# Will this change to a Trainium2 kernel pass its check?

The kernel runs 3 model parts in a row (granite350, mixerl, yuan) on the 8 cores of one Trainium2 chip. It is written with Tile and Bass and kept as a source tree under src/, which a build step joins into one file. The check builds it, runs it in the instruction-level simulator with the race detector on, and compares the outputs with a reference. The source before the change passes.

## The change

~~~diff
--- a/src/common/consts.py
+++ b/src/common/consts.py
@@ -5,9 +5,8 @@
         self.big = big
         self.ident = region("ident", [128, 128], BF, 2)
         self.ident32 = region("ident32", [128, 128], F32, 4)
-        self.tri = region("tri", [128, 128], BF, 2)
-        self.maskT = region("maskT", [128, 2, 128], BF, 2)
-        self.mask = region("mask", [128, 2, 128], BF, 2)
+        self.edge = region("edge", [128, 264], BF, 2)
+        self.ahead = region("ahead", [128, 256], BF, 2)
         self.half = region("half", [128, 1], F32, 4)
         self.zeros = region("zeros", [128, 256], BF, 2)
         self.raw = region("raw", [32, 128], BF, 2)
@@ -35,23 +34,11 @@
         p.mark(g.memset(self.half[:], -0.5))
         S.leave(p, self.ident, self.half)
         return ident
-    def build_mask(self, S, nc, pid):
-        p, g, big = S.pool, nc.gpsimd, self.big
-        g.memset(self.maskT[:, 0, :], 0.0)
-        p.settle(g.memset(self.tri[:], 0.0))
-        g.memset(self.maskT[:, 1, :], big)
-        p.settle(g.affine_select(out=self.tri[:], in_=self.tri[:], compare_op=ALU.is_ge, fill=big, base=0, pattern=[[1, 128]], channel_multiplier=-1))
-        own = self.tri[:].rearrange("p (i c) -> p c i", c=8)[:, bass.ds(pid, 1), :].broadcast_to((128, 4, 16))
-        for b in range(2):
-            mask = g.tensor_copy(self.maskT[:, b, 64 * b : 64 * b + 64].rearrange("p (g i) -> p g i", g=4), own)
-        return p.settle(mask)
-    def turn_masks(self, S, nc, bank, mask):
-        out = bank.bitcast(BF)[:, 0:256]
-        S.pe.wait(S.pool, mask)
-        for b in range(2):
-            last = nc.tensor.transpose(out[:, 128 * b : 128 * b + 128], self.maskT[:, b, :], self.ident[:])
-        S.dve.wait(S.pe, S.pe.mark(last))
-        return S.dve.mark(nc.vector.tensor_copy(self.mask[:].rearrange("p b t -> p (b t)"), out))
+    def build_ahead(self, S, nc, pid):
+        p, g, edge = S.pool, nc.gpsimd, self.edge[96:128]
+        p.settle(g.memset(edge, 0.0))
+        p.settle(g.affine_select(out=edge, in_=edge, compare_op=ALU.is_ge, fill=self.big, base=7, pattern=[[-1, 264]], channel_multiplier=8))
+        return p.settle(g.tensor_copy(self.ahead[96:128], self.edge[96:128, bass.ds(7 - pid, 256)]))
     def turn_rows(self, S, nc, bank):
         n = self.row_parts[-1][1]
         out = bank.bitcast(BF)[:, 0:n]
--- a/src/granite350/attention.py
+++ b/src/granite350/attention.py
@@ -3,11 +3,14 @@
 from src.granite350 import keys, probs, query, scores
 def run(S, nc, k):
     m, c, ar, st = k.g, k.consts, k.arena, k.attn
-    st.ready[0] = st.ready[1] = []
+    first, second, empty = keys.turn(S, nc, k, 0, 4)
+    st.ready[0], st.ready[1] = [first], [second]
+    warm.keep(S, nc, k, 6, 6)
     st.vx_ready = keys.values(S, nc, k)
     for t, zeros in zip(scores.ORDER, (0, 5, 3, 4)):
         scores.unit(S, nc, k, 0, t)
         warm.keep(S, nc, k, 6, zeros)
+    S.pe.wait(*empty)
     scores.rows(S, nc, k, 0)
     nothing = lambda: None
     for kv in range(4):
@@ -21,19 +24,19 @@
         ][kv]
         probs.head(S, nc, k, kv, between)
     nc.scalar.preload_act_table(ACT.Silu)
-    S.leave(S.pe, m.hT, k.stream.tiles["w_q1"], m.kall, m.kT, m.qT, m.mrow, m.vx, m.qr, m.mixN, c.ident, c.mask, c.maskT, c.zeros, *m.p)
+    S.leave(S.pe, m.hT, k.stream.tiles["w_q1"], m.kall, m.kT, m.kTp, m.qT, m.mrow, m.vx, m.qr, m.mixN, c.ident, c.zeros, *m.p)
     S.leave(S.act, m.kT, m.qT, *m.p)
-    S.leave(S.dve, m.kT, m.qT, m.mrow, m.mixN, m.mixT, m.small, m.rope_a, m.rope_b, k.cos, k.sin)
-    S.leave(S.pool, m.qr, m.rope_a, m.rope_b)
+    S.leave(S.dve, m.kT, m.kTp, m.qT, m.mrow, m.mixN, m.mixT, m.small, m.rope_a, m.rope_b, k.cos, k.sin)
+    S.leave(S.pool, m.kT, m.kTp, m.qr, m.rope_a, m.rope_b)
 def project(S, nc, k):
     st = k.attn
     st.bank_free[1], st.rotated = query.second(S, nc, k, 7)
 def turn(S, nc, k):
     st = k.attn
     S.pe.wait(S.dve, st.max_done[7])
-    marks = keys.turn(S, nc, k, 1, 0)
-    marks += [query.turn(S, nc, k, kv, kv, st.rotated) for kv in (2, 3)]
-    st.ready[2] = st.ready[3] = marks
+    first, second, empty = keys.turn(S, nc, k, 1, 0)
+    turned = [query.turn(S, nc, k, kv, kv, st.rotated) for kv in (2, 3)]
+    st.ready[2], st.ready[3] = [first, empty, *turned], [second]
 def flip(S, nc, k, kp):
     m, c, st = k.g, k.consts, k.attn
     S.pe.wait(S.dve, st.max_done[15])
--- a/src/granite350/front.py
+++ b/src/granite350/front.py
@@ -11,16 +11,26 @@
     m, c = k.g, k.consts
     ident = c.build(S, nc)
     zeros = S.dve.mark(nc.vector.memset(c.zeros[:], 0.0))
+    S.act.wait(S.dve, zeros)
+    plain = m.kTp[96:128].rearrange("p k b t -> p (k b t)").rearrange("p (n c) -> p n c", c=256)
+    S.act.mark(nc.scalar.copy(plain, c.zeros[96:128].unsqueeze(1).broadcast_to((32, 12, 256))))
+    S.leave(S.act, m.kTp, c.zeros)
     nc.vector.memset(m.vx[:, :, :, 64:65], 1.0)
-    nc.vector.memset(m.qT[64:128], 0.0)
-    S.dve.mark(nc.vector.memset(m.kT[64:128], 0.0))
-    S.leave(S.dve, c.zeros, m.vx, m.qT, m.kT)
+    nc.vector.memset(m.kT[64:96], 1.0)
+    nc.vector.memset(m.kTp[64:96], 1.0)
+    nc.vector.memset(m.qT[64:96], 0.0)
+    S.dve.wait(S.pool, ident)
+    rows = m.qT[96:128].rearrange("p k (t j) g i -> p (k t) (j g i)", j=2)
+    one = c.ident[96:128, 96:128].rearrange("p (j i) -> p j i", j=2).unsqueeze(2).broadcast_to((32, 2, 4, 16))
+    S.dve.settle(nc.vector.tensor_copy(rows[:, 0].rearrange("p (j g i) -> p j g i", j=2, g=4), one))
+    S.dve.mark(nc.vector.tensor_copy(rows[:, 1:16], rows[:, 0:1].broadcast_to((32, 15, 128))))
+    S.leave(S.dve, c.zeros, c.ident, m.vx, m.qT, m.kT, m.kTp)
     S.pe.wait(S.pool, ident)
     S.pe.wait(S.dve, zeros)
-    warm.beat(S, nc, k, 5, 18)
+    warm.beat(S, nc, k, 5, 22)
 def run(S, nc, k):
     m, c, ar = k.g, k.consts, k.arena
-    mask = c.build_mask(S, nc, k.pid_pool)
+    ahead = c.build_ahead(S, nc, k.pid_pool)
     S.dve.settle(nc.vector.tensor_copy(c.cols[:, 0:16], c.gains[0][:]))
     ss = norms.square_sum(S, nc, m.junk0[:], m.x[:], k.ss1)
     S.pool.wait(S.act, ss)
@@ -37,16 +47,18 @@
     for h in range(2):
         S.pe.wait(S.dve, flipped[h])
         done = accumulate(S, nc, ar.bank(2)[:, 0:256], [(m.hT[:, i, :], w[:, i, :]) for i in range(4 * h, 4 * h + 4)], first=h == 0, last=h == 1)
-    warm.keep(S, nc, k, 5, 20)
+    warm.keep(S, nc, k, 5, 8)
     S.dve.wait(S.pe, done)
     S.dve.wait(S.pool, r1)
     a, b = m.rope_a[:, 0:256], m.rope_b[:, 0:256]
     S.dve.settle(rope.products(nc, k, ar.bank(2)[:, 0:256], a, b))
     S.dve.mark(rope.combine(nc.vector, m.kr[:], a, b))
     S.leave(S.dve, m.kr)
-    c.turn_masks(S, nc, ar.bank(4), mask)
-    S.leave(S.pe, m.x, m.hT, w, c.ident, c.maskT, c.zeros, *ar.pairs[0:3])
-    S.leave(S.dve, m.hT, m.rope_a, m.rope_b, m.small, c.gains[0], c.cols, c.mask, k.cos, k.sin, *ar.pairs[0:3])
-    S.leave(S.act, m.x, m.junk0, m.small)
-    S.leave(S.pool, c.half, c.tri, c.maskT, m.small)
+    S.dve.wait(S.pool, ahead)
+    rows = m.kT[96:128].rearrange("p k (t b) n -> p (k t) (b n)", b=2)
+    S.dve.settle(nc.vector.tensor_copy(rows, c.ahead[96:128].unsqueeze(1).broadcast_to((32, 16, 256))))
+    S.leave(S.dve, m.kT, c.gains[0], c.cols)
+    S.leave(S.act, m.x, m.junk0)
+    S.leave(S.pool, c.half, c.edge, c.ahead)
+    S.leave(S.pe, m.x, w)
 
--- a/src/granite350/keys.py
+++ b/src/granite350/keys.py
@@ -5,12 +5,16 @@
     bank = k.arena.bank(bank).bitcast(BF)
     srcs = [m.kall[:, b, 128 * kp : 128 * kp + 128] for b in range(8)]
     t = transpose.blocks(S, nc, c.ident, [bank[:, 128 * b : 128 * b + 128] for b in range(8)], srcs)
-    marks = []
-    for q, (line, copy) in enumerate(((S.dve, nc.vector.tensor_copy), (S.act, nc.scalar.copy))):
-        line.wait(S.pe, t)
-        dst = m.kT[0:64, 2 * kp + q].rearrange("p b t -> p (b t)")
-        marks.append((line, line.mark(copy(dst, bank[64 * q : 64 * q + 64, :]))))
-    return marks
+    flat = lambda tile, kv: tile[0:64, kv].rearrange("p b t -> p (b t)")
+    q, r = 2 * kp, 2 * kp + 1
+    S.dve.wait(S.pe, t)
+    S.dve.settle(nc.vector.tensor_copy(flat(m.kT, q), bank[0:64, :]))
+    first = S.dve.mark(nc.vector.tensor_copy(flat(m.kTp, q), flat(m.kT, q)[:, 0:768]))
+    S.act.wait(S.pe, t)
+    empty = S.act.mark(nc.scalar.copy(flat(m.kT, r), bank[64:128, :]))
+    S.pool.wait(S.act, empty)
+    second = S.pool.settle(nc.gpsimd.tensor_copy(flat(m.kTp, r), flat(m.kT, r)[:, 0:768]))
+    return (S.dve, first), (S.pool, second), (S.act, empty)
 def values(S, nc, k):
     m, done = k.g, []
     for kp in range(2):
--- a/src/granite350/order.py
+++ b/src/granite350/order.py
@@ -13,12 +13,12 @@
     with k.beats.section("granite_consts") as S:
         front.constants(S, nc, k)
     k.pid_pool = nc.gpsimd.partition_id()
+    k.attn = query.State()
     with k.beats.section("granite_front") as S:
         front.run(S, nc, k)
-    ex.send(g.kall[:], g.kr[:], **rows_to_all)
-    with k.beats.section("granite_query") as S:
         query.run(S, nc, k)
-    ex.send(g.vall[:], g.v[:], **rows_to_all)
+    for out, src in ((g.kall, g.kr), (g.vall, g.v)):
+        ex.send(out[:], src[:], **rows_to_all)
     k.stream.batch("w_q1", sent=(g.kr, g.v))
     k.stream.batch("w_o1", gains[1], rows, *own, "y_in1", behind=(g.kall, g.vall))
     with k.beats.section("granite_own") as S:
--- a/src/granite350/plan.py
+++ b/src/granite350/plan.py
@@ -16,6 +16,7 @@
         qr=at("qr", "qr", [128, 1024]),
         vx=at("vx", "vx", [128, 8, 4, 65]),
         kT=at("kT", "kT", [128, 4, 8, 128]),
+        kTp=ar.place("g_kTp", [128, 4, 6, 128], BF, RECV + 36928),
         qT=at("qT", "qT", [128, 4, 8, 4, 16]),
         p=[at("p", f"p{i}", [128, 512], at=1024 * i) for i in range(4)],
         mixT=at("mixT", "mixT", [128, 2, 4, 128]),
--- a/src/granite350/probs.py
+++ b/src/granite350/probs.py
@@ -18,14 +18,15 @@
     _values(S, nc, k, kv, len(PACKS) - 1)
     _normalize(S, nc, k, kv)
 def _scores(S, nc, k, kv, pack):
-    m, c, st = k.g, k.consts, k.attn
+    m, st = k.g, k.attn
     q = st.packs
     bank = k.arena.bank(4 + q % 2)
     S.pe.wait(S.act, st.exp_done.get(q - 2, 0))
     for b, at, n in spans(pack):
-        rhs = m.qT[:, kv, 2 * (b // 2) :].rearrange("p j g i -> p (j g i)")
-        nc.tensor.matmul(bank[:, at : at + 128 * n], lhsT=m.kT[:, kv, b, :], rhs=rhs, start=True, stop=False)
-        last = nc.tensor.matmul(bank[:, at : at + 128], lhsT=c.ident[:], rhs=c.maskT[:, b % 2, :], start=False, stop=True)
+        queries = m.qT[:, kv, 2 * (b // 2) :].rearrange("p j g i -> p (j g i)")
+        last = nc.tensor.matmul(bank[:, at : at + 128], lhsT=m.kT[:, kv, b, :], rhs=queries[:, 0:128], start=True, stop=True)
+        if n > 1:
+            last = nc.tensor.matmul(bank[:, at + 128 : at + 128 * n], lhsT=m.kTp[:, kv, b, :], rhs=queries[:, 128:], start=True, stop=True)
     S.act.wait(S.pe, S.pe.mark(last))
     S.act.wait(S.pe, st.values_done.get(q - 4, 0))
     st.exp_done[q] = S.act.mark(nc.scalar.activation(m.p[q % 4][:], bank, ACT.Exp, scale=C.SCORE_SCALE))
--- a/src/granite350/query.py
+++ b/src/granite350/query.py
@@ -1,7 +1,7 @@
-from src.common import transpose, warm
+from src.common import transpose
 from src.common.matmul import accumulate
-from src.common.types import ACT, BF
-from src.granite350 import keys, rope
+from src.common.types import ALU, BF
+from src.granite350 import rope
 class State:
     def __init__(self):
         self.ready, self.vx_ready, self.packs = {}, [], 0
@@ -9,29 +9,23 @@
         self.normed, self.bank_free, self.mix_ready = {}, {}, {}
 def run(S, nc, k):
     m, c, ar = k.g, k.consts, k.arena
-    k.attn = st = State()
-    S.pool.settle(nc.gpsimd.memset(m.kT[64:65], 1.0))
-    S.leave(S.pool, m.kT)
     w_q, w_v = (k.stream.tiles[n] for n in ("w_q0", "w_v"))
     rotated = []
     for kv in range(2):
         cols = slice(256 * kv, 256 * kv + 256)
-        S.dve.wait(S.pe, accumulate(S, nc, ar.bank(kv)[:, 0:256], [(m.hT[:, i, :], w_q[:, i, cols]) for i in range(8)]))
+        S.dve.wait(S.pe, accumulate(S, nc, ar.bank(3 + kv)[:, 0:256], [(m.hT[:, i, :], w_q[:, i, cols]) for i in range(8)]))
         a, b = m.rope_a[:, cols], m.rope_b[:, cols]
-        S.dve.settle(rope.products(nc, k, ar.bank(kv)[:, 0:256], a, b))
+        S.dve.settle(rope.products(nc, k, ar.bank(3 + kv)[:, 0:256], a, b))
         rotated.append((S.dve, S.dve.mark(rope.combine(nc.vector, m.qr[:, cols], a, b))))
-    warm.keep(S, nc, k, 2, 4)
-    st.ready[0] = [turn(S, nc, k, 0, 6, rotated[0])]
-    for q, mark in enumerate(keys.turn(S, nc, k, 0, 4)):
-        st.ready.setdefault(q, []).append(mark)
-    S.act.wait(S.pe, accumulate(S, nc, ar.bank(5)[:, 0:256], [(m.hT[:, i, :], w_v[:, i, :]) for i in range(8)]))
-    S.act.mark(nc.scalar.activation(m.v[:], ar.bank(5)[:, 0:256], ACT.Copy, scale=k.r1))
-    S.leave(S.act, m.v)
-    st.ready[1].append(turn(S, nc, k, 1, 7, rotated[1]))
-    S.act.mark(nc.scalar.copy(m.junk0[0:1, 0:2], c.ident[0:1, 0:2]))
-    S.leave(S.pe, m.hT, m.qr, m.kall, c.ident, c.zeros, *ar.pairs, w_q, w_v)
-    S.leave(S.dve, m.rope_a, m.rope_b, m.qr, m.qT, m.kT, m.small, k.cos, k.sin, ar.pairs[0], *ar.pairs[2:4])
-    S.leave(S.act, m.qT, m.kT, m.small, m.junk0, *ar.pairs[2:4])
+    turn(S, nc, k, 0, 6, rotated[0])
+    S.dve.wait(S.pe, accumulate(S, nc, ar.bank(5)[:, 0:256], [(m.hT[:, i, :], w_v[:, i, :]) for i in range(8)]))
+    S.dve.mark(nc.vector.tensor_scalar(m.v[:], ar.bank(5)[:, 0:256], k.r1, None, op0=ALU.mult))
+    S.leave(S.dve, m.v)
+    turn(S, nc, k, 1, 7, rotated[1])
+    S.leave(S.pe, m.hT, m.qr, c.ident, c.zeros, *ar.pairs, w_q, w_v)
+    S.leave(S.dve, m.hT, m.rope_a, m.rope_b, m.qr, m.qT, m.small, k.cos, k.sin, *ar.pairs)
+    S.leave(S.act, m.qT, m.small, ar.pairs[3])
+    S.leave(S.pool, m.small)
 def second(S, nc, k, bank):
     S.dve.wait(S.pe, project(S, nc, k, 1, bank))
     emptied = S.dve, S.dve.mark(products(nc, k, 1, bank))
--- a/src/granite350/scores.py
+++ b/src/granite350/scores.py
@@ -1,20 +1,19 @@
 from src.common.types import ALU, AX
 ORDER = (3, 2, 1, 0)
 def unit(S, nc, k, kv, t):
-    m, c, st = k.g, k.consts, k.attn
+    m, st = k.g, k.attn
     u, turn = 4 * kv + t, 4 * kv + ORDER.index(t)
     pair, n = k.arena.pairs[turn % 2], 256 * (t + 1)
     S.pe.wait(S.dve, st.max_done.get(turn - 2, 0))
     for mark in st.ready[kv]:
         S.pe.wait(*mark)
     lhsT = m.qT[:, kv, 2 * t : 2 * t + 2].rearrange("p j g i -> p (j g i)")
-    keys = m.kT[:, kv].rearrange("p b t -> p (b t)")
-    for a in range(0, n, 512):
-        b = min(a + 512, n)
-        nc.tensor.matmul(pair[:, a:b], lhsT=lhsT, rhs=keys[:, a:b], start=True, stop=b < n)
-    diag = pair[:, 256 * t : n]
-    last = nc.tensor.matmul(diag, lhsT=c.ident[:], rhs=c.mask[:].rearrange("p b t -> p (b t)"), start=False, stop=True)
-    S.dve.wait(S.pe, S.pe.mark(last))
+    keys = m.kTp[:, kv].rearrange("p b t -> p (b t)")
+    for a in range(0, n - 256, 512):
+        b = min(a + 512, n - 256)
+        nc.tensor.matmul(pair[:, a:b], lhsT=lhsT, rhs=keys[:, a:b], start=True, stop=True)
+    own = m.kT[:, kv, 2 * t : 2 * t + 2].rearrange("p b t -> p (b t)")
+    S.dve.wait(S.pe, S.pe.mark(nc.tensor.matmul(pair[:, n - 256 : n], lhsT=lhsT, rhs=own, start=True, stop=True)))
     inst = nc.vector.tensor_reduce(m.mrow[:, u : u + 1], pair[:, 0:n], axis=AX.X, op=ALU.max, negate=True)
     st.max_done[turn] = S.dve.mark(inst)
 def rows(S, nc, k, kv):
~~~

## Review

The diff drops masks, adds kTp, edge and ahead, and rewrites the handovers in front.py, where a new ACT copy and several leave lists change. The first question is how front.py orders its engines before the change, and which tiles each leave list covers.

~~~text
$ cat -n src/granite350/front.py | sed -n '1,55p'
1	import concourse.bass as bass
2	from src.common import norms, transpose, warm
3	from src.common.matmul import accumulate
4	from src.common.types import ALU, BF
5	from src.granite350 import config as C
6	from src.granite350 import plan, rope
7	def own_rows(k, name, tile):
8	    rows = k.w[name].rearrange("(p c) d -> p c d", c=8)[:, bass.ds(k.pid_sp, 1), :]
9	    return k.nc.sync, tile, k.sems[name], [(tile[:], rows)]
10	def constants(S, nc, k):
11	    m, c = k.g, k.consts
12	    ident = c.build(S, nc)
13	    zeros = S.dve.mark(nc.vector.memset(c.zeros[:], 0.0))
14	    nc.vector.memset(m.vx[:, :, :, 64:65], 1.0)
15	    nc.vector.memset(m.qT[64:128], 0.0)
16	    S.dve.mark(nc.vector.memset(m.kT[64:128], 0.0))
17	    S.leave(S.dve, c.zeros, m.vx, m.qT, m.kT)
18	    S.pe.wait(S.pool, ident)
19	    S.pe.wait(S.dve, zeros)
20	    warm.beat(S, nc, k, 5, 18)
21	def run(S, nc, k):
22	    m, c, ar = k.g, k.consts, k.arena
23	    mask = c.build_mask(S, nc, k.pid_pool)
24	    S.dve.settle(nc.vector.tensor_copy(c.cols[:, 0:16], c.gains[0][:]))
25	    ss = norms.square_sum(S, nc, m.junk0[:], m.x[:], k.ss1)
26	    S.pool.wait(S.act, ss)
27	    r1 = norms.rsqrt(S, nc, k.r1, k.ss1, 1 / C.DIM, C.EPS, c.half[:])
28	    flipped = []
29	    for h in range(2):
30	        out = ar.bank(h).bitcast(BF)
31	        t = transpose.blocks(S, nc, c.ident, [out[:, 128 * i : 128 * i + 128] for i in range(4)], [plan.tile(m.x[:], 4 * h + i) for i in range(4)])
32	        S.dve.wait(S.pe, t)
33	        gain = k.g_a[:, 4 * h : 4 * h + 4].unsqueeze(2).broadcast_to((128, 4, 128))
34	        src = out[:, 0:512].rearrange("p (k t) -> p k t", k=4)
35	        flipped.append(S.dve.mark(nc.vector.tensor_tensor(m.hT[:, 4 * h : 4 * h + 4, :], src, gain, op=ALU.mult)))
36	    w = k.stream.tiles["w_k"]
37	    for h in range(2):
38	        S.pe.wait(S.dve, flipped[h])
39	        done = accumulate(S, nc, ar.bank(2)[:, 0:256], [(m.hT[:, i, :], w[:, i, :]) for i in range(4 * h, 4 * h + 4)], first=h == 0, last=h == 1)
40	    warm.keep(S, nc, k, 5, 20)
41	    S.dve.wait(S.pe, done)
42	    S.dve.wait(S.pool, r1)
43	    a, b = m.rope_a[:, 0:256], m.rope_b[:, 0:256]
44	    S.dve.settle(rope.products(nc, k, ar.bank(2)[:, 0:256], a, b))
45	    S.dve.mark(rope.combine(nc.vector, m.kr[:], a, b))
46	    S.leave(S.dve, m.kr)
47	    c.turn_masks(S, nc, ar.bank(4), mask)
48	    S.leave(S.pe, m.x, m.hT, w, c.ident, c.maskT, c.zeros, *ar.pairs[0:3])
49	    S.leave(S.dve, m.hT, m.rope_a, m.rope_b, m.small, c.gains[0], c.cols, c.mask, k.cos, k.sin, *ar.pairs[0:3])
50	    S.leave(S.act, m.x, m.junk0, m.small)
51	    S.leave(S.pool, c.half, c.tri, c.maskT, m.small)
~~~

The lines show that each leave list names one engine's line and some tiles, and that front.run ends with four of them after turn_masks. The diff merges the front and query sections, so what leave, mark, settle and wait do to counts matters. Where are these defined?

~~~text
$ grep -rnE 'def (leave|mark|settle|wait|section|square_sum|rsqrt|keep|beat|blocks|accumulate|place|at|region|partition_id)\b|class ' src
src/common/transpose.py:1:def blocks(S, nc, ident, out, sources):
src/common/warm.py:1:def keep(S, nc, k, bank, count):
src/common/warm.py:4:def beat(S, nc, k, bank, count):
src/common/section.py:1:class Line:
src/common/section.py:4:    def mark(self, inst):
src/common/section.py:8:    def settle(self, inst):
src/common/section.py:11:    def wait(self, line, n):
src/common/section.py:15:class Section:
src/common/section.py:29:    def leave(self, line, *tensors):
src/common/section.py:32:class Beats:
src/common/section.py:36:    def section(self, name):
src/common/arena.py:9:class Arena:
src/common/arena.py:20:    def place(self, name, shape, dtype, offset):
src/common/arena.py:31:class Region:
src/common/stream.py:4:class Stream:
src/common/stream.py:24:    def place(self, n):
src/common/consts.py:3:class Consts:
src/common/matmul.py:1:def accumulate(S, nc, out, pairs, first=True, last=True):
src/common/exchange.py:4:class Exchange:
src/common/norms.py:2:def square_sum(S, nc, junk, src, out):
src/common/norms.py:7:def rsqrt(S, nc, out, in_, scale, eps, half):
src/granite350/query.py:5:class State:
src/granite350/plan.py:6:    def at(cell, name, shape, dtype=BF, at=0):
src/build.py:43:class Module:
src/build.py:112:            self.edit(n.lineno, line.index(n.name.encode(), line.index(b"class " if isinstance(n, ast.ClassDef) else b"def ", n.col_offset) + 4), n.name, self.prefix + n.name)
src/build.py:181:    def place(name):
src/mixerl/plan.py:5:    def at(cell, name, shape, dtype=BF, at=0, wide=False):
src/yuan/plan.py:6:    def at(cell, name, shape, dtype=BF, at=0):
src/yuan/fold.py:11:def section(k, a, b):
~~~

The result answers where they live: Line and Section stand in src/common/section.py. The diff adds S.leave(S.act, m.kTp, c.zeros) in constants and joins two sections. What do mark, settle, wait and leave do to the semaphore count, and what closes a section?

~~~text
$ cat -n src/common/section.py | sed -n '1,60p'
1	class Line:
2	    def __init__(self, eng, sem):
3	        self.eng, self.sem, self.n, self.met = eng, sem, 0, {}
4	    def mark(self, inst):
5	        inst.then_inc(self.sem, 1)
6	        self.n += 1
7	        return self.n
8	    def settle(self, inst):
9	        self.wait(self, self.mark(inst))
10	        return self.n
11	    def wait(self, line, n):
12	        if n > self.met.get(line, 0):
13	            self.eng.wait_ge(line.sem, n)
14	            self.met[line] = n
15	class Section:
16	    def __init__(self, tc, sems, name):
17	        self.tc, self.name, self.done = tc, name, {}
18	        nc = tc.nc
19	        self.pe, self.act, self.dve, self.pool = (Line(e, s) for e, s in zip((nc.tensor, nc.scalar, nc.vector, nc.gpsimd), sems))
20	    def __enter__(self):
21	        self.body = self.tc.tile_critical(name=self.name, done=self.done)
22	        self.body.__enter__()
23	        return self
24	    def __exit__(self, *exc):
25	        for line in (self.pe, self.act, self.dve, self.pool):
26	            if line.n:
27	                self.done.setdefault((line.sem, line.n), [])
28	        return self.body.__exit__(*exc)
29	    def leave(self, line, *tensors):
30	        if line.n:
31	            self.done.setdefault((line.sem, line.n), []).extend(t[:] for t in tensors)
32	class Beats:
33	    def __init__(self, tc):
34	        self.tc, self.k = tc, 0
35	        self.sets = [[tc.alloc_semaphore(f"{e}{i}") for e in ("pe", "act", "dve", "pool")] for i in range(2)]
36	    def section(self, name):
37	        self.k += 1
38	        return Section(self.tc, self.sets[self.k % 2], name)
~~~

A leave files tensors under the engine's count at that moment, when that count is not zero, and section sets alternate by parity. The diff's leaves list c.ahead for Pool, while a DVE copy reads it before that leave. Where do Consts regions lie, what do rows and build do, and does affine_select on a slice suit?

~~~text
$ cat -n src/common/consts.py | sed -n '1,72p'
1	import concourse.bass as bass
2	from src.common.types import ALU, BF, F32
3	class Consts:
4	    def __init__(self, region, big):
5	        self.big = big
6	        self.ident = region("ident", [128, 128], BF, 2)
7	        self.ident32 = region("ident32", [128, 128], F32, 4)
8	        self.tri = region("tri", [128, 128], BF, 2)
9	        self.maskT = region("maskT", [128, 2, 128], BF, 2)
10	        self.mask = region("mask", [128, 2, 128], BF, 2)
11	        self.half = region("half", [128, 1], F32, 4)
12	        self.zeros = region("zeros", [128, 256], BF, 2)
13	        self.raw = region("raw", [32, 128], BF, 2)
14	        self.gains = [region(f"gains{i}", [128, 16], BF, 2) for i in range(2)]
15	        self.cols = region("cols", [128, 64], F32, 4)
16	        self.gain_parts, self.row_parts = [], []
17	    def gain(self, src, order):
18	        i = len(self.gain_parts)
19	        self.gain_parts.append((self.gains[i // 2][:, 8 * (i % 2) : 8 * (i % 2) + 8], src.rearrange(order, p=128, k=8 if "h" not in order else 4)))
20	        return self.cols[:, 8 * i : 8 * i + 8]
21	    def turned(self, src):
22	        at, n = sum(b - a for a, b, _ in self.row_parts), src.shape[0] // 128
23	        self.row_parts.append((at, at + n, src))
24	        return self.cols[:, 32 + at : 32 + at + n]
25	    def gain_loads(self, a, b):
26	        for dst, src in self.gain_parts[a:b]:
27	            yield dst.rearrange("p (h k) -> p h k", h=2) if len(src.shape) == 3 else dst, src
28	    def row_loads(self):
29	        for a, b, src in self.row_parts:
30	            yield self.raw[a:b, :], src.rearrange("(k p) -> k p", p=128)
31	    def build(self, S, nc):
32	        p, g = S.pool, nc.gpsimd
33	        p.settle(g.memset(self.ident[:], 0.0))
34	        ident = p.mark(g.affine_select(out=self.ident[:], in_=self.ident[:], compare_op=ALU.not_equal, fill=1.0, base=0, pattern=[[-1, 128]], channel_multiplier=1))
35	        p.mark(g.memset(self.half[:], -0.5))
36	        S.leave(p, self.ident, self.half)
37	        return ident
38	    def build_mask(self, S, nc, pid):
39	        p, g, big = S.pool, nc.gpsimd, self.big
40	        g.memset(self.maskT[:, 0, :], 0.0)
41	        p.settle(g.memset(self.tri[:], 0.0))
42	        g.memset(self.maskT[:, 1, :], big)
43	        p.settle(g.affine_select(out=self.tri[:], in_=self.tri[:], compare_op=ALU.is_ge, fill=big, base=0, pattern=[[1, 128]], channel_multiplier=-1))
44	        own = self.tri[:].rearrange("p (i c) -> p c i", c=8)[:, bass.ds(pid, 1), :].broadcast_to((128, 4, 16))
45	        for b in range(2):
46	            mask = g.tensor_copy(self.maskT[:, b, 64 * b : 64 * b + 64].rearrange("p (g i) -> p g i", g=4), own)
47	        return p.settle(mask)
48	    def turn_masks(self, S, nc, bank, mask):
49	        out = bank.bitcast(BF)[:, 0:256]
50	        S.pe.wait(S.pool, mask)
51	        for b in range(2):
52	            last = nc.tensor.transpose(out[:, 128 * b : 128 * b + 128], self.maskT[:, b, :], self.ident[:])
53	        S.dve.wait(S.pe, S.pe.mark(last))
54	        return S.dve.mark(nc.vector.tensor_copy(self.mask[:].rearrange("p b t -> p (b t)"), out))
55	    def turn_rows(self, S, nc, bank):
56	        n = self.row_parts[-1][1]
57	        out = bank.bitcast(BF)[:, 0:n]
58	        S.dve.wait(S.pe, S.pe.mark(nc.tensor.transpose(out, self.raw[0:n, :], self.ident[0:n, 0:n])))
59	        nc.vector.tensor_copy(self.cols[:, 16:32], self.gains[1][:])
60	        done = S.dve.settle(nc.vector.tensor_copy(self.cols[:, 32 : 32 + n], out))
61	        S.leave(S.pe, self.raw)
62	        S.leave(S.dve, self.gains[1])
63	        return done
~~~

The tiles edge and ahead fill partitions 96 to 127 from 7+8e-s, and the slice from 7-pid takes 256 of edge's 264 columns; whether channel_multiplier counts from the slice is open. The diff puts kTp at RECV+36928. Which tiles surround it, and where do kT, m.small and p lie?

~~~text
$ cat -n src/granite350/plan.py | sed -n '1,60p'
1	from types import SimpleNamespace
2	from src.common.arena import RECV
3	from src.common.types import BF, F32
4	ORDER = "(h p k) -> p h k"
5	def tensors(ar):
6	    def at(cell, name, shape, dtype=BF, at=0):
7	        return ar.cell(cell, "g_" + name, shape, dtype, at)
8	    return SimpleNamespace(
9	        x=at("x", "x", [128, 1024]),
10	        y0=at("y0", "y0", [128, 1024]),
11	        hT=at("hT", "hT", [128, 8, 128]),
12	        rope_a=at("rope_a", "rope_a", [128, 1024], F32),
13	        rope_b=at("rope_b", "rope_b", [128, 1024], F32),
14	        kr=at("kr", "kr", [128, 256]),
15	        v=at("v", "v", [128, 256]),
16	        qr=at("qr", "qr", [128, 1024]),
17	        vx=at("vx", "vx", [128, 8, 4, 65]),
18	        kT=at("kT", "kT", [128, 4, 8, 128]),
19	        qT=at("qT", "qT", [128, 4, 8, 4, 16]),
20	        p=[at("p", f"p{i}", [128, 512], at=1024 * i) for i in range(4)],
21	        mixT=at("mixT", "mixT", [128, 2, 4, 128]),
22	        mixN=at("mixN", "mixN", [128, 2, 4, 2, 64]),
23	        small=at("small", "small", [128, 64], F32),
24	        mrow=at("small", "mrow", [128, 16], at=256),
25	        junk0=at("mixT", "junk0", [128, 1024]),
26	        x1=at("rope_a", "x1", [128, 1024], F32),
27	        hidT=at("rope_b", "hidT", [128, 4, 4, 128]),
28	        x1b=at("qr", "x1b", [128, 1024]),
29	        xs=at("xs", "xs", [128, 1024]),
30	        xo=at("xo", "xo", [128, 1026]),
31	        sg=[at("p", f"sg{i}", [128, 512], F32, 2048 * i) for i in range(2)],
32	        hid=[at("mixN", f"hid{i}", [128, 512], at=1024 * i) for i in range(2)],
33	        junk=at("qT", "junk", [128, 1024]),
34	        part=at("part", "part", [128, 1024]),
35	        xr=ar.place("g_xr", [128, 1026], BF, RECV + 22592),
36	        got=ar.place("g_got", [128, 1024], BF, RECV + 16448),
37	        kall=ar.place("g_kall", [128, 8, 256], BF, RECV),
38	        vall=ar.place("g_vall", [128, 8, 256], BF, RECV + 4096),
39	    )
40	def tile(x, t):
41	    return x.rearrange("p (h c k) -> p h k c", h=2, k=4)[:, t // 4, t % 4, :]
42	def loads(stream, w):
43	    def rows(name, h, cols=slice(0, 1024)):
44	        return w[name].rearrange("(h p k) n -> p h k n", h=2, k=4)[:, h, :, cols]
45	    def narrow(name):
46	        part = (w[name].rearrange("(h p k) n -> p h (k n)", h=2, k=4), lambda t: t[:].rearrange("p (h k) n -> p h (k n)", h=2))
47	        stream.add(name, [128, 8, 256], [part])
48	    def queries(n):
49	        parts = [(rows("w_q", h, slice(512 * n, 512 * n + 512)), lambda t, h=h: t[:, 4 * h : 4 * h + 4, :]) for h in range(2)]
50	        stream.add(f"w_q{n}", [128, 8, 512], parts)
51	    narrow("w_k")
52	    queries(0)
53	    narrow("w_v")
54	    queries(1)
55	    wo = w["w_o"].rearrange("(kp kv g e) n -> kp kv e g n", kp=2, kv=2, g=4)
56	    for kp in range(2):
57	        stream.add(f"w_o{kp}", [128, 4, 1024], [(wo[kp, kv], lambda t, kv=kv: t[64 * kv : 64 * kv + 64]) for kv in range(2)])
58	    for name in ("w_gate", "w_up"):
59	        for h in range(2):
60	            stream.add(f"{name}{h}", [128, 4, 1024], [(rows(name, h), lambda t: t[:])])
~~~

The section file showed how leaves are filed, and the diff uses kTp at RECV+36928, warm, norms, and partition_id arithmetic. Which lines in src place tiles at RECV offsets, bound the cells, and name mask, maskT, tri, edge, ahead or kTp?

~~~text
$ grep -rnE 'RECV|\.maskT?\b|\.tri\b|\.half\b|turn_masks|build_mask|36928|43072' src
src/common/arena.py:3:RING, CONST, RECV, WORK = 0, 106496, 110592, 163328
src/common/consts.py:8:        self.tri = region("tri", [128, 128], BF, 2)
src/common/consts.py:9:        self.maskT = region("maskT", [128, 2, 128], BF, 2)
src/common/consts.py:10:        self.mask = region("mask", [128, 2, 128], BF, 2)
src/common/consts.py:11:        self.half = region("half", [128, 1], F32, 4)
src/common/consts.py:35:        p.mark(g.memset(self.half[:], -0.5))
src/common/consts.py:36:        S.leave(p, self.ident, self.half)
src/common/consts.py:38:    def build_mask(self, S, nc, pid):
src/common/consts.py:40:        g.memset(self.maskT[:, 0, :], 0.0)
src/common/consts.py:41:        p.settle(g.memset(self.tri[:], 0.0))
src/common/consts.py:42:        g.memset(self.maskT[:, 1, :], big)
src/common/consts.py:43:        p.settle(g.affine_select(out=self.tri[:], in_=self.tri[:], compare_op=ALU.is_ge, fill=big, base=0, pattern=[[1, 128]], channel_multiplier=-1))
src/common/consts.py:44:        own = self.tri[:].rearrange("p (i c) -> p c i", c=8)[:, bass.ds(pid, 1), :].broadcast_to((128, 4, 16))
src/common/consts.py:46:            mask = g.tensor_copy(self.maskT[:, b, 64 * b : 64 * b + 64].rearrange("p (g i) -> p g i", g=4), own)
src/common/consts.py:48:    def turn_masks(self, S, nc, bank, mask):
src/common/consts.py:52:            last = nc.tensor.transpose(out[:, 128 * b : 128 * b + 128], self.maskT[:, b, :], self.ident[:])
src/common/consts.py:54:        return S.dve.mark(nc.vector.tensor_copy(self.mask[:].rearrange("p b t -> p (b t)"), out))
src/setup.py:2:from src.common.arena import CONST, RECV, Arena, Region
src/setup.py:20:    region = Region(ar, CONST, RECV)
src/granite350/probs.py:28:        last = nc.tensor.matmul(bank[:, at : at + 128], lhsT=c.ident[:], rhs=c.maskT[:, b % 2, :], start=False, stop=True)
src/granite350/front.py:23:    mask = c.build_mask(S, nc, k.pid_pool)
src/granite350/front.py:27:    r1 = norms.rsqrt(S, nc, k.r1, k.ss1, 1 / C.DIM, C.EPS, c.half[:])
src/granite350/front.py:47:    c.turn_masks(S, nc, ar.bank(4), mask)
src/granite350/front.py:48:    S.leave(S.pe, m.x, m.hT, w, c.ident, c.maskT, c.zeros, *ar.pairs[0:3])
src/granite350/front.py:49:    S.leave(S.dve, m.hT, m.rope_a, m.rope_b, m.small, c.gains[0], c.cols, c.mask, k.cos, k.sin, *ar.pairs[0:3])
src/granite350/front.py:51:    S.leave(S.pool, c.half, c.tri, c.maskT, m.small)
src/granite350/mixout.py:45:    k.r2_ready = S.pool.settle(norms.power(S, nc, k.r2, k.ss2, 1 / C.DIM, C.EPS, c.half[:]))
src/granite350/mixout.py:50:    S.leave(S.pool, m.xs, m.xo, m.small, c.half)
src/granite350/plan.py:2:from src.common.arena import RECV
src/granite350/plan.py:35:        xr=ar.place("g_xr", [128, 1026], BF, RECV + 22592),
src/granite350/plan.py:36:        got=ar.place("g_got", [128, 1024], BF, RECV + 16448),
src/granite350/plan.py:37:        kall=ar.place("g_kall", [128, 8, 256], BF, RECV),
src/granite350/plan.py:38:        vall=ar.place("g_vall", [128, 8, 256], BF, RECV + 4096),
src/granite350/attention.py:24:    S.leave(S.pe, m.hT, k.stream.tiles["w_q1"], m.kall, m.kT, m.qT, m.mrow, m.vx, m.qr, m.mixN, c.ident, c.mask, c.maskT, c.zeros, *m.p)
src/granite350/scores.py:16:    last = nc.tensor.matmul(diag, lhsT=c.ident[:], rhs=c.mask[:].rearrange("p b t -> p (b t)"), start=False, stop=True)
src/mixerl/hand.py:8:    norms.layernorm(S, nc, m.hn[0:EARLY, :], g.y0[0:EARLY, :], m.small[0:EARLY, 0:16], C.EPS, c.half[0:EARLY, :])
src/mixerl/hand.py:10:    S.leave(S.pool, m.small, c.half)
src/mixerl/plan.py:2:from src.common.arena import RECV
src/mixerl/plan.py:8:        return ar.place("m_" + name, shape, BF, RECV + at)
src/mixerl/channels.py:12:    S.dve.wait(S.pool, norms.rsqrt(S, nc, var, var, 1.0, C.EPS, c.half[:].broadcast_to((128, C.TILES))))
(46 lines in all)
~~~

RECV starts at 110592 and WORK at 163328, and the grep, cut at 40 of 46, leaves kTp's neighbours open. The diff rewrites the old leave lists of query.run and lets DVE scale v by k.r1. Which engines and banks do turn and second use, and does anything need the dropped marks?

~~~text
$ cat -n src/granite350/query.py | sed -n '1,80p'
1	from src.common import transpose, warm
2	from src.common.matmul import accumulate
3	from src.common.types import ACT, BF
4	from src.granite350 import keys, rope
5	class State:
6	    def __init__(self):
7	        self.ready, self.vx_ready, self.packs = {}, [], 0
8	        self.max_done, self.rows_done, self.exp_done, self.values_done = {}, {}, {}, {}
9	        self.normed, self.bank_free, self.mix_ready = {}, {}, {}
10	def run(S, nc, k):
11	    m, c, ar = k.g, k.consts, k.arena
12	    k.attn = st = State()
13	    S.pool.settle(nc.gpsimd.memset(m.kT[64:65], 1.0))
14	    S.leave(S.pool, m.kT)
15	    w_q, w_v = (k.stream.tiles[n] for n in ("w_q0", "w_v"))
16	    rotated = []
17	    for kv in range(2):
18	        cols = slice(256 * kv, 256 * kv + 256)
19	        S.dve.wait(S.pe, accumulate(S, nc, ar.bank(kv)[:, 0:256], [(m.hT[:, i, :], w_q[:, i, cols]) for i in range(8)]))
20	        a, b = m.rope_a[:, cols], m.rope_b[:, cols]
21	        S.dve.settle(rope.products(nc, k, ar.bank(kv)[:, 0:256], a, b))
22	        rotated.append((S.dve, S.dve.mark(rope.combine(nc.vector, m.qr[:, cols], a, b))))
23	    warm.keep(S, nc, k, 2, 4)
24	    st.ready[0] = [turn(S, nc, k, 0, 6, rotated[0])]
25	    for q, mark in enumerate(keys.turn(S, nc, k, 0, 4)):
26	        st.ready.setdefault(q, []).append(mark)
27	    S.act.wait(S.pe, accumulate(S, nc, ar.bank(5)[:, 0:256], [(m.hT[:, i, :], w_v[:, i, :]) for i in range(8)]))
28	    S.act.mark(nc.scalar.activation(m.v[:], ar.bank(5)[:, 0:256], ACT.Copy, scale=k.r1))
29	    S.leave(S.act, m.v)
30	    st.ready[1].append(turn(S, nc, k, 1, 7, rotated[1]))
31	    S.act.mark(nc.scalar.copy(m.junk0[0:1, 0:2], c.ident[0:1, 0:2]))
32	    S.leave(S.pe, m.hT, m.qr, m.kall, c.ident, c.zeros, *ar.pairs, w_q, w_v)
33	    S.leave(S.dve, m.rope_a, m.rope_b, m.qr, m.qT, m.kT, m.small, k.cos, k.sin, ar.pairs[0], *ar.pairs[2:4])
34	    S.leave(S.act, m.qT, m.kT, m.small, m.junk0, *ar.pairs[2:4])
35	def second(S, nc, k, bank):
36	    S.dve.wait(S.pe, project(S, nc, k, 1, bank))
37	    emptied = S.dve, S.dve.mark(products(nc, k, 1, bank))
38	    S.pool.wait(*emptied)
39	    return emptied, (S.pool, S.pool.mark(combine(nc.gpsimd, k, 1)))
40	def project(S, nc, k, n, bank):
41	    wq = k.stream.tiles[f"w_q{n}"]
42	    return accumulate(S, nc, k.arena.bank(bank), [(k.g.hT[:, i, :], wq[:, i, :]) for i in range(8)])
43	def products(nc, k, n, bank):
44	    half = slice(512 * n, 512 * n + 512)
45	    return rope.products(nc, k, k.arena.bank(bank), k.g.rope_a[:, half], k.g.rope_b[:, half])
46	def combine(eng, k, n):
47	    half = slice(512 * n, 512 * n + 512)
48	    return rope.combine(eng, k.g.qr[:, half], k.g.rope_a[:, half], k.g.rope_b[:, half])
49	def turn(S, nc, k, kv, bank, ready):
50	    m, c = k.g, k.consts
51	    line, copy = ((S.act, nc.scalar.copy), (S.dve, nc.vector.tensor_copy))[kv % 2]
52	    bank = k.arena.bank(bank).bitcast(BF)
53	    S.pe.wait(*ready)
54	    srcs = [m.qr[:, 256 * kv + 64 * g : 256 * kv + 64 * g + 64] for g in range(4)]
55	    t = transpose.blocks(S, nc, c.ident, [bank[0:64, 128 * g : 128 * g + 128] for g in range(4)], srcs)
56	    line.wait(S.pe, t)
57	    src = bank[0:64, 0:512].rearrange("p (g j i) -> p g j i", g=4, i=16)
58	    return line, line.mark(copy(m.qT[0:64, kv].rearrange("p j g i -> p g j i"), src))
~~~

query.turn sends kv 0 through ACT from bank 6 and kv 1 through DVE from bank 7, so the new bank 3+kv, 5, 6, 7 split collides with no reader. Still open is whether RECV+36928 to +43072 is shared. Which placements with explicit offsets and which Region and Arena rules do the plans show?

~~~text
$ grep -rnE 'wide|RECV|WORK|ar\.place|raise|assert|alloc|[0-9]{5}' src
src/common/section.py:35:        self.sets = [[tc.alloc_semaphore(f"{e}{i}") for e in ("pe", "act", "dve", "pool")] for i in range(2)]
src/common/arena.py:3:RING, CONST, RECV, WORK = 0, 106496, 110592, 163328
src/common/arena.py:4:END = 212832
src/common/arena.py:14:        at, self.cells = WORK, {}
src/common/arena.py:18:        assert at <= END, at
src/common/arena.py:19:        self.pairs = [nc.alloc_psum_tensor(f"pair{i}", [128, 1024], F32) for i in range(4)]
src/common/arena.py:21:        return self.nc.alloc_sbuf_tensor_at(name, list(shape), dtype, offset=self.base + offset)
src/common/arena.py:22:    def cell(self, cell, name, shape, dtype, at=0, wide=False):
src/common/arena.py:27:        assert wide or a + at + size <= b, (name, at, size)
src/common/arena.py:40:        assert self.at <= self.end, (name, self.at, self.end)
src/common/stream.py:7:        self.sems = [tc.alloc_semaphore(f"ring{i}") for i in range(RINGS)]
src/setup.py:2:from src.common.arena import CONST, RECV, Arena, Region
src/setup.py:20:    region = Region(ar, CONST, RECV)
src/setup.py:38:    k.sems = {n: tc.alloc_semaphore(f"in_{n}") for n in ("x", "cos", "sin", "gains", "late", "rows", *k.rows)}
src/granite350/plan.py:2:from src.common.arena import RECV
src/granite350/plan.py:35:        xr=ar.place("g_xr", [128, 1026], BF, RECV + 22592),
src/granite350/plan.py:36:        got=ar.place("g_got", [128, 1024], BF, RECV + 16448),
src/granite350/plan.py:37:        kall=ar.place("g_kall", [128, 8, 256], BF, RECV),
src/granite350/plan.py:38:        vall=ar.place("g_vall", [128, 8, 256], BF, RECV + 4096),
src/build.py:87:            assert isinstance(n.ctx, ast.Load) and n.lineno == n.end_lineno, f"{at}: not supported"
src/mixerl/plan.py:2:from src.common.arena import RECV
src/mixerl/plan.py:5:    def at(cell, name, shape, dtype=BF, at=0, wide=False):
src/mixerl/plan.py:6:        return ar.cell(cell, "m_" + name, shape, dtype, at, wide)
src/mixerl/plan.py:8:        return ar.place("m_" + name, shape, BF, RECV + at)
src/mixerl/plan.py:12:        hT=at("qT", "hT", [128, 8, 384], wide=True),
src/mixerl/plan.py:25:        got=[recv(16448 + 2048 * j, f"got{j}", [128, 8, 128]) for j in range(3)],
src/mixerl/plan.py:26:        y1=[recv(22592, "y1a", [128, 8, 2, 128]), recv(26688, "y1b", [128, 8, 128])],
src/yuan/plan.py:2:from src.common.arena import RECV
src/yuan/plan.py:9:        return ar.place("y_" + name, shape, BF, RECV + at)
src/yuan/plan.py:22:        got=[recv(28736 + 2048 * i, f"got{i}", [128, 8, 128]) for i in range(4)],
src/yuan/plan.py:23:        y0=recv(36928, "y0all", [128, 7, 1024]),
~~~

src/yuan/plan.py line 23 places y0all, [128, 7, 1024], at RECV+36928, the very start of kTp, so yuan's gathered tile and kTp share all 6144 kTp bytes. The other explicit offsets printed there end by 36928. Who sends into y0all, from what, and when against granite's attention?

~~~text
$ grep -rnE '\by0\b|y_in|\bex\.|partition_id|beats\.section|exchange|Exchange' src
src/common/warm.py:10:    with k.beats.section(f"warm{k.beats.k}") as S:
src/common/arena.py:6:    x=2048, y0=2048, hT=2048, rope_a=4096, rope_b=4096, kr=512, v=512, qr=2048, vx=4160, kT=8192, qT=4096, p=4096,
src/common/exchange.py:4:class Exchange:
src/results.py:3:    for t in (k.y.y0, *k.y.y2):
src/results.py:12:        start(out=rows, in_=y.y0[:, c - 1, :] if c else g.y0[:])
src/setup.py:4:from src.common.exchange import Exchange
src/setup.py:40:    buffers = [g.kall, g.vall, g.xr, g.got, m.xt, m.ht, m.x2full, *m.got, *m.y1, *y.got, y.y0, *y.y2]
src/setup.py:42:    k.ex = Exchange(tc, stack, buffers, 22)
src/granite350/mlp.py:98:        last = nc.vector.tensor_tensor(m.y0[:, half], m.got[:, half], m.x1[:, half], op=ALU.add)
src/granite350/mlp.py:100:    S.leave(S.dve, m.y0, m.got, m.x1)
src/granite350/order.py:10:    k.pid_sp = nc.sync.partition_id()
src/granite350/order.py:13:    with k.beats.section("granite_consts") as S:
src/granite350/order.py:15:    k.pid_pool = nc.gpsimd.partition_id()
src/granite350/order.py:16:    with k.beats.section("granite_front") as S:
src/granite350/order.py:18:    ex.send(g.kall[:], g.kr[:], **rows_to_all)
src/granite350/order.py:19:    with k.beats.section("granite_query") as S:
src/granite350/order.py:21:    ex.send(g.vall[:], g.v[:], **rows_to_all)
src/granite350/order.py:23:    k.stream.batch("w_o1", gains[1], rows, *own, "y_in1", behind=(g.kall, g.vall))
src/granite350/order.py:24:    with k.beats.section("granite_own") as S:
src/granite350/order.py:28:    ex.pair(g.xr[:], g.xo[:])
src/granite350/order.py:29:    k.stream.batch("y_in4", behind=(g.xr,), sent=(g.xo,))
src/granite350/order.py:30:    with k.beats.section("blank") as S:
src/granite350/order.py:32:    with k.beats.section("granite_other") as S:
src/granite350/order.py:37:    k.stream.batch("y_in7")
src/granite350/order.py:38:    ex.pair(g.got[:], g.part[:])
src/granite350/order.py:39:    with k.beats.section("granite_output") as S:
src/granite350/plan.py:10:        y0=at("y0", "y0", [128, 1024]),
src/mixerl/hand.py:8:    norms.layernorm(S, nc, m.hn[0:EARLY, :], g.y0[0:EARLY, :], m.small[0:EARLY, 0:16], C.EPS, c.half[0:EARLY, :])
src/mixerl/hand.py:9:    S.leave(S.dve, g.y0, m.hn, m.small)
src/mixerl/order.py:8:    nc, g, m, ex, section = k.nc, k.g, k.m, k.ex, k.beats.section
src/mixerl/order.py:10:    ex.send(m.xt[:], g.y0[0:EARLY, :], **own)
src/mixerl/order.py:13:    ex.send(m.ht[:], m.hn[0:EARLY, :], **own)
src/mixerl/order.py:22:    ex.gather_rows(m.x2full, m.x2b)
src/mixerl/order.py:31:        ex.scatter(m.got[j], m.part[j])
src/mixerl/order.py:39:    ex.gather_rows(m.y1[0], m.y1o[0])
src/mixerl/order.py:42:    ex.scatter(m.got[2], m.part[2])
src/yuan/order.py:5:    nc, m, y, ex, section = k.nc, k.m, k.y, k.ex, k.beats.section
src/yuan/order.py:13:    ex.gather(y.y0[:], k.g.y0[:])
src/yuan/order.py:18:        ex.scatter(y.got[i], y.part[i])
src/yuan/order.py:20:            ex.gather_rows(m.y1[1], m.y1o[1])
(46 lines in all)
~~~

yuan/order.py line 13 gathers g.y0 into y.y0, and g.y0 is written at granite350/mlp.py line 98, after granite's attention on the sending core. y.y0 is registered in setup.py line 40. Does Exchange make a sender wait until the receiver's memory under that buffer is free?

~~~text
$ cat -n src/common/exchange.py | sed -n '1,70p'
1	from concourse import mybir
2	from concourse.replica_groups import get_cc_xor_peer_info
3	from src.common.types import ALL, I32
4	class Exchange:
5	    def __init__(self, tc, stack, buffers, count):
6	        self.tc, self.k = tc, 0
7	        self.cc = stack.enter_context(tc.collective(replica_groups=ALL, shared_outs=[b[:] for b in buffers], sems=count))
8	    def send(self, out, src, **pattern):
9	        sem = self._next()
10	        inc = self.cc.remote_dma_broadcast_einops(out, src, remote_sem=sem, **pattern)
11	        self.cc.wait_inc(sem, inc, acquire=[out])
12	    def gather_rows(self, out, src):
13	        src = src[:].bitcast(I32)
14	        out, src = (_flat(t, n) for t, n in ((out[:].bitcast(I32), 2), (src, 1)))
15	        self.send(out, src, repeat="R p f -> S p R f")
16	    def scatter(self, out, src):
17	        self.send(out[:], _flat(src[:], 1), rearrange="R p (S f) -> S p R f")
18	    def pair(self, out, src):
19	        sem = self._next()
20	        for arm in self.tc.SwitchCoreId([mybir.EngineType.Pool], n=128):
21	            peer = get_cc_xor_peer_info(arm.logical % 128, 1)
22	            self.cc.remote_dma(out.bitcast(I32), src.bitcast(I32), remote_sem=sem, pid=peer.peer_pid, routing_id=peer.peer_routing_id, dma_engine_mask=peer.peer_dma_mask)
23	        self.cc.wait_inc(sem, bin(peer.peer_dma_mask).count("1"), acquire=[out])
24	    def gather(self, out, src):
25	        sem = self._next()
26	        for arm in self.tc.SwitchCoreId([mybir.EngineType.Pool], n=128):
27	            core = arm.logical % 128
28	            rank = core % 8
29	            if rank:
30	                peer = get_cc_xor_peer_info(core, rank)
31	                self.cc.remote_dma(out[:, rank - 1, :], src, remote_sem=sem, pid=peer.peer_pid, routing_id=peer.peer_routing_id, dma_engine_mask=peer.peer_dma_mask)
32	            else:
33	                masks = [get_cc_xor_peer_info(core + r, r).peer_dma_mask for r in range(1, 8)]
34	                self.cc.wait_inc(sem, sum(bin(m).count("1") for m in masks), acquire=[out])
35	    def _next(self):
36	        self.k += 1
37	        return self.cc.sems[self.k - 1]
38	def _flat(ap, dims):
39	    names = "abcd"[: len(ap.shape) - 1]
40	    kept, merged = names[: dims - 1], names[dims - 1 :]
41	    return ap.rearrange(f"p {' '.join(names)} -> p {' '.join(kept)} ({' '.join(merged)})") if len(merged) > 1 else ap
~~~

src/common/exchange.py line 7 opens one collective with all buffers as shared_outs, y.y0 included, and each wait_inc printed there lists its out tile in acquire. What does the library make of shared_outs, acquire, and other writes to overlapping memory?

~~~text
$ grep -rnE 'shared_outs|acquire\b' lib/concourse
(library or docs, not printed)
~~~

The grep listed uses under custom_comms, and docstring text such as mesh.py lines 105-106; overlap handling stays open. DVE now scales v by k.r1 and skips ahead's wait if r1 is later, while kT rows 65-95 become 1.0. What do rsqrt and square_sum return, and which qT rows does scores.rows fill?

~~~text
$ grep -rnE 'S\.(pool|act)\.(settle|mark)\(|accum|def (rsqrt|power|square_sum|rows|flip)|rsqrt\(|power\(|mrow|\[64|order\.run|\.run\(k' src
src/schedule.py:9:        granite.run(k)
src/schedule.py:10:        mixer.run(k)
src/schedule.py:11:        yuan.run(k)
src/common/matmul.py:1:def accumulate(S, nc, out, pairs, first=True, last=True):
src/common/norms.py:2:def square_sum(S, nc, junk, src, out):
src/common/norms.py:3:    return S.act.mark(nc.scalar.activation(junk, src, ACT.Square, accum_out=out))
src/common/norms.py:4:def power(S, nc, out, in_, scale, eps, half):
src/common/norms.py:5:    S.pool.settle(nc.gpsimd.tensor_scalar(out, in_, scale, eps, op0=ALU.mult, op1=ALU.add))
src/common/norms.py:7:def rsqrt(S, nc, out, in_, scale, eps, half):
src/common/norms.py:8:    return S.pool.mark(power(S, nc, out, in_, scale, eps, half))
src/common/norms.py:19:    S.dve.wait(S.pool, rsqrt(S, nc, stats[:, 13:14], stats[:, 13:14], 1.0, eps, half))
src/results.py:4:        S.pool.mark(nc.gpsimd.memset(t[:], 0.0))
src/granite350/query.py:2:from src.common.matmul import accumulate
src/granite350/query.py:13:    S.pool.settle(nc.gpsimd.memset(m.kT[64:65], 1.0))
src/granite350/query.py:19:        S.dve.wait(S.pe, accumulate(S, nc, ar.bank(kv)[:, 0:256], [(m.hT[:, i, :], w_q[:, i, cols]) for i in range(8)]))
src/granite350/query.py:27:    S.act.wait(S.pe, accumulate(S, nc, ar.bank(5)[:, 0:256], [(m.hT[:, i, :], w_v[:, i, :]) for i in range(8)]))
src/granite350/query.py:28:    S.act.mark(nc.scalar.activation(m.v[:], ar.bank(5)[:, 0:256], ACT.Copy, scale=k.r1))
src/granite350/query.py:31:    S.act.mark(nc.scalar.copy(m.junk0[0:1, 0:2], c.ident[0:1, 0:2]))
src/granite350/query.py:39:    return emptied, (S.pool, S.pool.mark(combine(nc.gpsimd, k, 1)))
src/granite350/query.py:42:    return accumulate(S, nc, k.arena.bank(bank), [(k.g.hT[:, i, :], wq[:, i, :]) for i in range(8)])
src/granite350/probs.py:31:    st.exp_done[q] = S.act.mark(nc.scalar.activation(m.p[q % 4][:], bank, ACT.Exp, scale=C.SCORE_SCALE))
src/granite350/mlp.py:2:from src.common.matmul import accumulate
src/granite350/mlp.py:38:            marks.append(accumulate(S, nc, out, [(rows[:, 4 * h + i, :], w[:, i, 512 * n : 512 * n + 512]) for i in range(4)], first=h == 0, last=h == 1))
src/granite350/mlp.py:45:    k.silu_done[f] = S.act.mark(nc.scalar.activation(m.sg[f % 2][:], bank, ACT.Silu, scale=factor))
src/granite350/mlp.py:53:def flip(S, nc, k, f):
src/granite350/mlp.py:69:        mark = accumulate(S, nc, k.arena.bank(4 + 2 * b + n), pairs, first=f == 0, last=f == 1)
src/granite350/mlp.py:84:            S.act.mark(nc.scalar.activation(m.part[:, half], ar.bank(6 + n), ACT.Copy, scale=C.RESIDUAL))
src/granite350/front.py:3:from src.common.matmul import accumulate
src/granite350/front.py:15:    nc.vector.memset(m.qT[64:128], 0.0)
src/granite350/front.py:16:    S.dve.mark(nc.vector.memset(m.kT[64:128], 0.0))
src/granite350/front.py:27:    r1 = norms.rsqrt(S, nc, k.r1, k.ss1, 1 / C.DIM, C.EPS, c.half[:])
src/granite350/front.py:39:        done = accumulate(S, nc, ar.bank(2)[:, 0:256], [(m.hT[:, i, :], w[:, i, :]) for i in range(4 * h, 4 * h + 4)], first=h == 0, last=h == 1)
src/granite350/mixout.py:45:    k.r2_ready = S.pool.settle(norms.power(S, nc, k.r2, k.ss2, 1 / C.DIM, C.EPS, c.half[:]))
src/granite350/mixout.py:46:    S.pool.mark(nc.gpsimd.tensor_copy(factors(m.xo), k.r2))
src/granite350/plan.py:24:        mrow=at("small", "mrow", [128, 16], at=256),
src/granite350/plan.py:43:    def rows(name, h, cols=slice(0, 1024)):
src/granite350/plan.py:57:        stream.add(f"w_o{kp}", [128, 4, 1024], [(wo[kp, kv], lambda t, kv=kv: t[64 * kv : 64 * kv + 64]) for kv in range(2)])
src/granite350/attention.py:24:    S.leave(S.pe, m.hT, k.stream.tiles["w_q1"], m.kall, m.kT, m.qT, m.mrow, m.vx, m.qr, m.mixN, c.ident, c.mask, c.maskT, c.zeros, *m.p)
src/granite350/attention.py:26:    S.leave(S.dve, m.kT, m.qT, m.mrow, m.mixN, m.mixT, m.small, m.rope_a, m.rope_b, k.cos, k.sin)
src/granite350/attention.py:37:def flip(S, nc, k, kp):
(60 lines in all)
~~~

The grep showed that rsqrt settles one Pool step and marks the next, so r1 comes after ahead; it printed no qT row that scores.rows fills, so that stays open. It also showed src/results.py line 4 clearing k.y.y0, which overlays kTp. The remaining question is whether the weighed risks leave the changed kernel passing.

## Verdict

1. The change replaces the added mask matmuls by one-hot rows 96-127 of qT against ahead rows in kT and zero rows in kTp, and joins the front and query sections.
2. ahead: Pool settles three steps (count 3). rsqrt settles and marks (norms.py 5, 8), giving 5. DVE has waited for r1 (front.py 42), so section.py 11-14 skips the wait for ahead safely.
3. v moves from ACT to DVE. The same r1 wait now covers k.r1, where a section boundary stood before.
4. rope_a is rewritten by the query part; DVE order and the settled kT copy separate that from the earlier combine. Banks 3, 4, 5, 6 and 7 do not collide with bank 2.
5. keys.turn settles DVE before kTp, and Pool waits for ACT before its copy; ready carries both results and empty guards the bank.
6. The mask condition is 128b+n <= 8e+pid, as before. The shift 7-pid ends by 263 of 264 columns. The slice-relative partition origin of affine_select is open.
7. The heaviest risk is that kTp shares RECV+36928 with yuan's y0all, which results.py 4 clears. schedule.py 9-11 puts yuan after granite and mixerl, and attention leaves kTp for PE, DVE and Pool. The clear likely follows attention in the blank section. The library's treatment of shared_outs is unread and open.
8. Also open is whether the maximum fills qT row 64 alone; likely it does. On balance the kernel likely passes.

Forecast: passes.

## The check

~~~text
tile_stack_granite350_mixerl_yuan.py: 42 modules, 1363 lines
Relative error of output 0 in the simulator: 1.542e-03
Relative error of output 1 in the simulator: 3.785e-03
Relative error of output 2 in the simulator: 4.892e-03
1 passed
~~~

## What the pass rests on

The changed kernel passed with relative errors up to 4.892e-03, so the merged handovers hold in this run. The wait in src/granite350/front.py on r1 now covers the rope, the ahead copy and the scaling of v. Which lines read and write k.r1, and which waits for Pool stand before them?

~~~text
$ grep -rnE '\br1\b|wait\(S\.pool|S\.pool\.(mark|settle|wait)\(' src
src/common/norms.py:5:    S.pool.settle(nc.gpsimd.tensor_scalar(out, in_, scale, eps, op0=ALU.mult, op1=ALU.add))
src/common/norms.py:8:    return S.pool.mark(power(S, nc, out, in_, scale, eps, half))
src/common/norms.py:18:    S.pool.wait(S.dve, mean_var(S, nc, src, stats))
src/common/norms.py:19:    S.dve.wait(S.pool, rsqrt(S, nc, stats[:, 13:14], stats[:, 13:14], 1.0, eps, half))
src/results.py:4:        S.pool.mark(nc.gpsimd.memset(t[:], 0.0))
src/setup.py:29:    k.ss1, k.r1, k.ss2, k.r2 = (k.g.small[:, i : i + 1] for i in range(4))
src/granite350/query.py:22:    S.dve.mark(nc.vector.tensor_scalar(m.v[:], ar.bank(5)[:, 0:256], k.r1, None, op0=ALU.mult))
src/granite350/query.py:32:    S.pool.wait(*emptied)
src/granite350/query.py:33:    return emptied, (S.pool, S.pool.mark(combine(nc.gpsimd, k, 1)))
src/granite350/probs.py:40:    S.pe.wait(S.pool, st.vx_ready[kv])
src/granite350/mlp.py:9:    S.act.wait(S.pool, k.r2_ready)
src/granite350/mlp.py:10:    S.dve.wait(S.pool, k.r2_ready)
src/granite350/front.py:22:    S.dve.wait(S.pool, ident)
src/granite350/front.py:28:    S.pe.wait(S.pool, ident)
src/granite350/front.py:36:    S.pool.wait(S.act, ss)
src/granite350/front.py:37:    r1 = norms.rsqrt(S, nc, k.r1, k.ss1, 1 / C.DIM, C.EPS, c.half[:])
src/granite350/front.py:52:    S.dve.wait(S.pool, r1)
src/granite350/front.py:57:    S.dve.wait(S.pool, ahead)
src/granite350/rope.py:7:            out.rearrange("p (h e) -> p h e", e=32), v, k.r1, table[:].unsqueeze(1).broadcast_to((128, n, 32)), op0=ALU.mult, op1=ALU.mult
src/granite350/mixout.py:42:    S.pool.wait(S.act, ss)
src/granite350/mixout.py:43:    S.pool.wait(S.dve, k.x1T_ready[1])
src/granite350/mixout.py:45:    k.r2_ready = S.pool.settle(norms.power(S, nc, k.r2, k.ss2, 1 / C.DIM, C.EPS, c.half[:]))
src/granite350/mixout.py:46:    S.pool.mark(nc.gpsimd.tensor_copy(factors(m.xo), k.r2))
src/granite350/keys.py:15:    S.pool.wait(S.act, empty)
src/granite350/keys.py:16:    second = S.pool.settle(nc.gpsimd.tensor_copy(flat(m.kTp, r), flat(m.kT, r)[:, 0:768]))
src/granite350/keys.py:22:        done += [S.pool.mark(nc.gpsimd.tensor_copy(m.vx[:, :, 2 * kp : 2 * kp + 2, 0:64], src))] * 2
src/mixerl/order.py:16:        S.pool.mark(nc.gpsimd.tensor_copy(k.consts.ident32[:], k.consts.ident[:]))
src/mixerl/channels.py:10:    S.pool.wait(S.dve, S.dve.mark(last))
src/mixerl/channels.py:12:    S.dve.wait(S.pool, norms.rsqrt(S, nc, var, var, 1.0, C.EPS, c.half[:].broadcast_to((128, C.TILES))))
src/yuan/norm.py:17:    S.pool.wait(S.act, norms.square_sum(S, nc, *rows[0]))
src/yuan/norm.py:18:    S.pool.wait(S.dve, S.dve.mark(nc.vector.tensor_tensor_reduce(rows[1][0], rows[1][1], rows[1][1], 1.0, 0.0, ALU.mult, ALU.add, rows[1][2])))
src/yuan/norm.py:22:    S.dve.wait(S.pool, k.r_ready)
src/yuan/hidden.py:19:    S.dve.wait(S.pool, S.pool.n)
src/yuan/hidden.py:69:    S.pool.wait(S.pool, S.pool.n)
src/yuan/hidden.py:71:        S.pool.settle(nc.gpsimd.memset(rows[a:b], 0.0))
~~~

The grep shows DVE reading k.r1 at src/granite350/rope.py line 7 and src/granite350/query.py line 22, while Pool writes it through rsqrt at src/granite350/front.py line 37. Line 52 waits for r1; line 57 names only the earlier ahead count. Does the check catch the loss of line 52 alone?

Line 52 of src/granite350/front.py makes DVE wait for r1, the Pool count after both rsqrt steps. It guards the rope products of k and q, and since the change also the scaling of v at src/granite350/query.py line 22, which a section boundary ordered before. Without it, line 57 waits for ahead alone, a count from before rsqrt, so nothing likely orders the Pool writes of k.r1 with the DVE reads. The kernel should fail with a data race on the small tile.

~~~diff
--- a/src/granite350/front.py
+++ b/src/granite350/front.py
@@ -49,7 +49,6 @@
         done = accumulate(S, nc, ar.bank(2)[:, 0:256], [(m.hT[:, i, :], w[:, i, :]) for i in range(4 * h, 4 * h + 4)], first=h == 0, last=h == 1)
     warm.keep(S, nc, k, 5, 8)
     S.dve.wait(S.pe, done)
-    S.dve.wait(S.pool, r1)
     a, b = m.rope_a[:, 0:256], m.rope_b[:, 0:256]
     S.dve.settle(rope.products(nc, k, ar.bank(2)[:, 0:256], a, b))
     S.dve.mark(rope.combine(nc.vector, m.kr[:], a, b))
~~~

The build succeeds, and the simulator then stops in the front section with a RaceCondition between the Pool write and a DVE read of k.r1 in the tile g_small.

~~~text
tile_stack_granite350_mixerl_yuan.py: 42 modules, 1362 lines
E   concourse.bass_interp.WorkerRaceCondition: Worker process crashed during simulation: 1 (exit code 1), 2 (exit code 1), 3 (exit code 1), 4 (exit code 1), 5 (exit code 1), 6 (exit code 1), 7 (exit code 1), 8 (exit code 1)
E   Worker 1 raised bass_rust.RaceCondition: Single-core race (core 0)
E   READ(timed_kernel/g_small_112) without proper synchronization with prior op WRITE(timed_kernel/g_small_112) which is Pool instruction #14, but this READ is only synchronized with Pool instructions through #8.
E   Prior Instruction I-295 :  PL TensorTensor wait:S[DMAHOSTGEN0_88]>=16 out=[dt.float32@timed_kernel/g_small_112_set+1:[[64, 128], [1, 1]]] in=[dt.float32@timed_kernel/g_small_112_set+1:[[64, 128], [1, 1]], dt.float32@timed_kernel/half_189_set:[[1, 128], [1, 1]]] op=AluOpType.pow  update:S[pool0]++1 layer=timed_kernel
E   Current Instruction I-327 : DVE TensorScalarPtr wait:S[in_cos]>=16 out=[dt.float32@timed_kernel/g_rope_a_97_set:[[1024, 128], [1, 256]]] in=[dt.float32@pair1_set:[[1024, 128], [1, 256]], dt.float32@timed_kernel/g_small_112_set+1:[[64, 128], [1, 1]], dt.bfloat16@timed_kernel/cos_195_set:[[32, 128], [0, 8], [1, 32]]] op0=AluOpType.mult reverse0=False op1=AluOpType.mult reverse1=False apply_transpose=False is_tensor_scalar_addr=False is_scalar_tensor_tensor=True is_tensor_tensor_scan=False negate_second_output=False  layer=timed_kernel
E   Prior WRITE AP: PhysicalAccessPattern(ap=[[64, 128], [1, 1]], offset=1, dtype=dt.float32, dynamic_ap_info=None, memref='timed_kernel/g_small_112', memsetref='timed_kernel/g_small_112_set', shape_register=None, bass_ap=None)
E   Current READ AP: PhysicalAccessPattern(ap=[[64, 128], [1, 1]], offset=1, dtype=dt.float32, dynamic_ap_info=None, memref='timed_kernel/g_small_112', memsetref='timed_kernel/g_small_112_set', shape_register=None, bass_ap=None)
E   Shadow view of prior WRITE:53
E   Shadow view of current READ:53
E   Prior Instruction Traceback:
E     File "test_sim_stack_granite350_mixerl_yuan.py", line 1161, in test_tile_stack_granite350_mixerl_yuan
E       _rtest()
E     File "test_sim_stack_granite350_mixerl_yuan.py", line 867, in test_tile_stack_granite350_mixerl_yuan
E       _ret = tile_stack_granite350_mixerl_yuan_kernel(tc, ins, outs)
E     File "src/main.py:11, in tile_stack_granite350_mixerl_yuan_kernel
E       schedule__run(tc, ins, outs)
E     File "src/schedule.py:9, in schedule__run
E       granite350_order__run(k)
E     File "src/granite350/order.py:18, in granite350_order__run
E       granite350_front__run(S, nc, k)
E     File "src/granite350/front.py:37, in granite350_front__run
E       r1 = common_norms__rsqrt(S, nc, k.r1, k.ss1, 1 / granite350_config__DIM, granite350_config__EPS, c.half[:])
E     File "src/common/norms.py:8, in common_norms__rsqrt
E       return S.pool.mark(common_norms__power(S, nc, out, in_, scale, eps, half))
E     File "src/common/norms.py:6, in common_norms__power
E       return nc.gpsimd.tensor_tensor(out, out, half, op=common_types__ALU.pow)
E   Current Instruction Traceback:
E     File "test_sim_stack_granite350_mixerl_yuan.py", line 1161, in test_tile_stack_granite350_mixerl_yuan
E       _rtest()
E     File "test_sim_stack_granite350_mixerl_yuan.py", line 867, in test_tile_stack_granite350_mixerl_yuan
E       _ret = tile_stack_granite350_mixerl_yuan_kernel(tc, ins, outs)
E     File "src/main.py:11, in tile_stack_granite350_mixerl_yuan_kernel
E       schedule__run(tc, ins, outs)
E     File "src/schedule.py:9, in schedule__run
E       granite350_order__run(k)
E     File "src/granite350/order.py:18, in granite350_order__run
E       granite350_front__run(S, nc, k)
E     File "src/granite350/front.py:53, in granite350_front__run
E       S.dve.settle(granite350_rope__products(nc, k, ar.bank(2)[:, 0:256], a, b))
E     File "src/granite350/rope.py:6, in granite350_rope__products
E       last = nc.vector.scalar_tensor_tensor(
E   caused by RuntimeError: in instruction I-327: OpDebugInfo(OpDebugInfoData { op_name: None, tensorizer_id: None, filename: Some("tile_stack_granite350_mixerl_yuan.py"), lineno: Some(554), bass_funcname: Some("granite350_rope__products"), kernel_name: Some("test_tile_stack_granite350_mixerl_yuan:timed_kernel"), 
E   (The other workers' errors are in this exception's `raised`, and on stderr.)
1 failed
~~~

## Why

In the changed kernel, src/granite350/front.py line 52 makes DVE wait for r1, the Pool count that rsqrt marks at src/common/norms.py line 8. That count comes after the Pool pow write of k.r1, which lies in g_small, and after the settled writes of ahead. The wait stands before the rope products in front.run and, in the joined section, before the scaling of v at src/granite350/query.py line 22. With it the kernel passed; without it the run stopped with RaceCondition at the rope read of g_small, against the pow write. That failure does not isolate the v read, the ahead copy or the memory kTp shares with y0all. In these runs, the rope products in front.run held behind a DVE wait for rsqrt's returned Pool count and failed when that wait was removed.

Read before the verdict: src/granite350/front.py:1-55, src/common/section.py:1-60, src/common/consts.py:1-72, src/granite350/plan.py:1-60, src/granite350/query.py:1-80, src/common/exchange.py:1-70.
